# Will this change to a Trainium2 kernel pass its check?

The kernel runs 3 model parts in a row (jina, sd15, granite350) on the 8 cores of one Trainium2 chip. It is written with Tile and Bass and kept as a source tree under src/, which a build step joins into one file. The check builds it, runs it in the instruction-level simulator with the race detector on, and compares the outputs with a reference. The source before the change passes.

## The change

~~~diff
--- a/src/common/arena.py
+++ b/src/common/arena.py
@@ -10,11 +10,11 @@
     "granite_feed": (6, 12),
     "jina_rows": (33, 60),
     "jina_attn": (93, 66),
-    "granite_past": (93, 16),
-    "granite_wq": (109, 16),
-    "granite_wo": (125, 16),
-    "granite_wkv": (141, 8),
-    "sd15_rows": (149, 10),
+    "sd15_rows": (93, 10),
+    "granite_past": (103, 16),
+    "granite_wq": (119, 16),
+    "granite_wo": (135, 16),
+    "granite_wkv": (151, 8),
     "sd15_weights": (159, 30),
     "granite_values": (159, 16),
     "granite_rows": (176, 13),
--- a/src/common/consts.py
+++ b/src/common/consts.py
@@ -25,11 +25,12 @@
     ])
 def make(k):
     c = k.const
-    with Section(k, "consts", c.eye_f, c.eye, c.ones, *c.eps.values()) as s:
+    with Section(k, "consts", c.eye_f, c.eye, *c.eps.values()) as s:
+        d = s.dve(k.dve.memset(c.ones[:], 1.0))
+        s.out(s.DVE, d, c.ones)
         for t in c.raw:
             d = s.dve(k.dve.memset(t[:], 0.0))
             s.out(s.DVE, d, t)
-        s.dve(k.dve.memset(c.ones[:], 1.0))
         for e, t in c.eps.items():
             s.dve(k.dve.memset(t[:], e))
         s.dve(k.dve.tensor_copy(out=c.eye[:], in_=c.eye_f[:]))
--- a/src/common/stream.py
+++ b/src/common/stream.py
@@ -3,10 +3,12 @@
         self.k = k
         self.rings = {"sp": [k.tc.alloc_semaphore(f"load_sp{i}") for i in range(10)], "act": [k.tc.alloc_semaphore(f"load_act{i}") for i in range(6)]}
         self.turn = {"sp": 0, "act": 0}
-    def load(self, name, loads, queue="sp"):
+    def load(self, name, loads, queue="sp", after=None):
         ring, done, total, own = self.rings[queue], {}, {}, {}
         engine = {"sp": self.k.sp, "act": self.k.act}[queue]
         with self.k.tc.tile_critical(name=name, done=done):
+            if after is not None:
+                engine.keepalive_nop([engine.lower_ap(after[:])])
             for tensor, dst, src in loads:
                 if tensor.name not in own:
                     own[tensor.name] = ring[self.turn[queue] % len(ring)], tensor
@@ -18,6 +20,8 @@
                 engine.dma_start(out=dst, in_=src).then_inc(sem, 16)
                 total[sem] = total.get(sem, 0) + 16
             last = {}
+            if after is not None:
+                last[own[loads[0][0].name][0]] = [after]
             for sem, tensor in own.values():
                 last.setdefault(sem, []).append(tensor)
             for sem, tensors in last.items():
--- /dev/null
+++ b/src/common/warm.py
@@ -0,0 +1,8 @@
+from src.common.section import Section
+def warm(k, bank, n):
+    ones = k.const.ones
+    with Section(k, "warm", ones, bank) as s:
+        for _ in range(n):
+            last = k.pe.matmul(bank[:, 0:512], lhsT=ones[:], rhs=ones[:].unsqueeze(1).to_broadcast([128, 4, 128]), start=True, stop=True)
+        s.pe(last)
+
--- a/src/granite/attend.py
+++ b/src/granite/attend.py
@@ -42,10 +42,14 @@
         p = s.act(k.act.activation(out=t.p_new[:], in_=new, func=ACT.Exp, scale=SCALE))
         k.pe.wait_ge(s.ACT, a)
         n = s.pe(mm.acc(k, sums, ((c.ones[:, 0:64], t.pt[:, parity].rearrange("p b h -> p (b h)")) for parity in range(2))))
-        for i in range(PAIRS):
-            b, h = divmod(i, KV)
-            at = HEADS * b + 4 * h
-            last = mm.acc(k, mix[:, at : at + 4], ((t.values[i // 16][:, i % 16, 64 * x : 64 * x + 64], t.pt[:, x, b, 4 * h : 4 * h + 4]) for x in range(2)))
+        for x in range(2):
+            for i in range(PAIRS):
+                b, h = divmod(i, KV)
+                at = HEADS * b + 4 * h
+                last = k.pe.matmul(
+                    mix[:, at : at + 4], lhsT=t.values[i // 16][:, i % 16, 64 * x : 64 * x + 64], rhs=t.pt[:, x, b, 4 * h : 4 * h + 4],
+                    start=x == 0 and i == 0, stop=x == 1, skip_group_check=True,
+                )
         _normalize(k, s, n, p, s.pe(last), mix, sums)
 def _maxima(k, s, at, turned, rows):
     t = k.granite
--- a/src/granite/load.py
+++ b/src/granite/load.py
@@ -6,14 +6,12 @@
     return [(part, part[:], src[:, STEP * i : STEP * i + STEP, :]) for i, part in enumerate(parts)]
 def _weight(k, w, name):
     return w, w[:], k.ins[f"granite350_w_{name}"][:, :].rearrange(TILED, p=128)
-def past_keys(k):
-    k.stream.load("g_load_keys", _past(k, "k", k.granite.past))
-def projections(k):
+def past_keys(k, after):
+    k.stream.load("g_load_keys", _past(k, "k", k.granite.past), after=after)
+def past_values(k, after):
+    k.stream.load("g_load_values", _past(k, "v", k.granite.values), after=after)
+def weights(k, names, after):
     t = k.granite
-    k.stream.load("g_load_qkv", [_weight(k, w, x) for w, x in ((t.wq, "q"), (t.wk, "k"), (t.wv, "v"), (t.wo, "o"))])
-def past_values(k):
-    k.stream.load("g_load_values", _past(k, "v", k.granite.values))
-def feed(k):
-    t = k.granite
-    k.stream.load("g_load_feed", [_weight(k, w, x) for w, x in ((t.w_gate, "gate"), (t.w_up, "up"), (t.w_down, "down"))])
+    tensors = {"q": t.wq, "k": t.wk, "v": t.wv, "o": t.wo, "gate": t.w_gate, "up": t.w_up, "down": t.w_down}
+    k.stream.load("g_load_w", [_weight(k, tensors[x], x) for x in names], after=after)
 
--- a/src/jina/attend.py
+++ b/src/jina/attend.py
@@ -21,11 +21,11 @@
     slots = p.part.slots
     return [SimpleNamespace(p=p, i=i, slot=slot, c=c, b=(first + 3 * i + c) % 2) for i, slot in enumerate(slots) for c in range(3)]
 def scores(k, u, bank):
-    t, b, eye = k.jina, u.b, k.const.eye
+    t, b = k.jina, u.b
     rows = slice(64, 128) if u.c == 1 else slice(0, 64)
     q, key = (t.q_c, t.k_c) if u.c == 2 else (t.q_ab, t.k_ab)
     both = lambda ap: ap.rearrange("p (a j) -> p a j", a=2)
-    with Section(k, "j_scores", q, key, t.bias[u.c], t.s[b], t.low[b], t.sum[b], t.inv[b], eye) as s:
+    with Section(k, "j_scores", q, key, t.bias[u.c], t.s[b], t.low[b]) as s:
         for lo, hi in ((0, 512), (512, 768)):
             last = k.pe.matmul(bank[:, lo:hi], lhsT=q[rows, 128 * u.slot : 128 * u.slot + 128], rhs=key[rows, lo:hi], start=True, stop=True)
         n = s.pe(last)
@@ -37,16 +37,15 @@
         s.out(s.DVE, d, bank)
         k.act.wait_ge(s.DVE, d)
         a = s.act(k.act.activation(out=t.p[b][:], in_=t.s[b][:], func=ACT.Exp, bias=t.low[b][:], scale=-1.0, accum_out=t.sum[b][:]))
-        s.out(s.ACT, a, t.p[b])
-        k.dve.wait_ge(s.ACT, a)
+        s.out(s.ACT, a, t.p[b], t.sum[b])
+def turn(k, u):
+    t, b, b4, b5 = k.jina, u.b, k.ps.b4, k.ps.b5
+    with Section(k, "j_turn", t.pt[b], t.sum[b], t.inv[b], k.const.eye) as s:
+        at = lambda j: slice(128 * j, 128 * j + 128)
         d = s.dve(k.dve.reciprocal(out=t.inv[b][:], in_=t.sum[b][:]))
         k.dve.wait_ge(s.DVE, d)
-        d = s.dve(k.dve.tensor_scalar(out=t.diag[b][:], in0=eye[:], scalar1=t.inv[b][:], scalar2=None, op0=ALU.mult))
-        s.out(s.DVE, d, t.diag[b])
-def turn(k, u):
-    t, b, b4, b5 = k.jina, u.b, k.ps.b4, k.ps.b5
-    with Section(k, "j_turn", t.pt[b]) as s:
-        at = lambda j: slice(128 * j, 128 * j + 128)
+        d = s.dve(k.dve.tensor_scalar(out=t.diag[b][:], in0=k.const.eye[:], scalar1=t.inv[b][:], scalar2=None, op0=ALU.mult))
+        k.pe.wait_ge(s.DVE, d)
         for j in range(4):
             last = mm.turn(k, b4[:, at(j)], t.p[b][:, at(j)], t.diag[b][:])
         n = s.pe(last)
--- a/src/jina/plan.py
+++ b/src/jina/plan.py
@@ -14,6 +14,7 @@
         _feed(p, r)
     t.xo = r.place("j_xo", [96, D])
     t.xo_t = r.place("j_xo_t", [128, TILES, 96], F32)
+    t.y_s = r.place("s_y", [32, 640])
     return t
 def _attention(t, r):
     t.x = [r.place(f"j_x{i}", [128, D]) for i in range(6)]
--- a/src/jina/qkv.py
+++ b/src/jina/qkv.py
@@ -2,13 +2,14 @@
 from src.common import mm, vectors
 from src.common.section import Section
 ACT, ALU = mybir.ActivationFunctionType, mybir.AluOpType
+def turn(k):
+    t = k.jina
+    with Section(k, "j_turn_x", *t.x, t.x_t, k.const.eye, k.ps.P0, k.ps.P1) as s:
+        _turn(k, s)
 def project(k):
-    t, ps, eye = k.jina, k.ps, k.const.eye
-    used = (*t.x, t.x_t, t.wq, t.wk, t.wv, t.k_ab, t.k_c, t.q_ab, t.q_c, t.v, eye, k.const.vec[0], ps.P0, ps.P1, ps.b4, ps.b5, ps.b6, ps.b7)
+    t, ps = k.jina, k.ps
+    used = (t.x_t, t.wq, t.wk, t.wv, t.k_ab, t.k_c, t.q_ab, t.q_c, t.v, k.const.vec[0], ps.P0, ps.P1, ps.b4, ps.b5, ps.b6, ps.b7)
     with Section(k, "j_qkv", *used) as s:
-        free = _turn(k, s)
-        for sem, at in free[-2:]:
-            k.pe.wait_ge(sem, at)
         _project(k, s)
 def _turn(k, s):
     t, free = k.jina, []
@@ -26,7 +27,6 @@
         else:
             k.dve.wait_ge(s.PE, n)
             free.append((s.DVE, s.dve(k.dve.tensor_copy(out=dst, in_=src))))
-    return free
 def _features(k, ps, w, lo, hi, n):
     t = k.jina
     for a in range(0, n, 512):
--- a/src/schedule.py
+++ b/src/schedule.py
@@ -1,5 +1,6 @@
 from src.common import consts, exchange, ffn, norm, rows_out, vectors
 from src.common.ctx import Ctx
+from src.common.warm import warm
 from src.granite import attend as g_attend
 from src.granite import config as granite
 from src.granite import feed as g_feed
@@ -44,16 +45,18 @@
     consts.load_own(k)
     vectors.load(k, name(jina.VECTORS)[:3], "act")
     ffn.table(k, ffn.LOGS)
+    warm(k, k.ps.b7, 10)
     vectors.load(k, name(jina.VECTORS)[3:], "sp")
     k.dve.memset(k.jina.wo_c[64:128], 0.0)
     j_load.own(k)
     s_load.memory(k)
     vectors.load(k, name(sd15.VECTORS + granite.VECTORS), "sp")
-    s_load.weights(k)
+    s_load.attention(k)
     g_keys.shift_table(k)
     j_attend.bias_tiles(k)
     for p in (k.jina.crit, k.jina.rest):
         k.dve.memset(p.mix[:], 0.0)
+    j_qkv.turn(k)
     vectors.make(k, 0, k.ps.b7)
     j_qkv.project(k)
 def _jina(k):
@@ -62,41 +65,40 @@
     a, b, c = j_attend.scores, j_attend.turn, j_attend.mix
     u = j_attend.units(crit, 0) + j_attend.units(rest, 3)
     a(k, u[0], ps.P0), a(k, u[1], ps.P1), b(k, u[0]), a(k, u[2], ps.P0), c(k, u[0])
-    b(k, u[1]), a(k, u[3], ps.P1), c(k, u[1]), b(k, u[2]), c(k, u[2])
+    b(k, u[1]), c(k, u[1]), b(k, u[2]), c(k, u[2])
     exchange.scatter(k, crit.mix_in[:], crit.mix[:])
     j_mixer.own_rows(k)
-    b(k, u[3]), a(k, u[4], ps.P0), c(k, u[3])
+    a(k, u[3], ps.P0), b(k, u[3]), a(k, u[4], ps.P0), c(k, u[3])
+    s_load.feed(k, crit.mix_in)
     j_mixer.project(k, crit)
-    b(k, u[4]), a(k, u[5], ps.P0)
     norm.layer(k, j_mixer.job(k, crit, "a"))
     exchange.gather(k, crit.all[:], crit.x1_b[:].rearrange(FLAT))
     ffn.table(k, ffn.TANH)
     j_mixer.add_bias(k, crit)
-    c(k, u[4]), b(k, u[5]), a(k, u[6], ps.P0), c(k, u[5]), b(k, u[6]), a(k, u[7], ps.P0), c(k, u[6])
+    b(k, u[4]), a(k, u[5], ps.P0), c(k, u[4]), b(k, u[5]), a(k, u[6], ps.P0), c(k, u[5])
     banks = (ps.P1[:, 0:512], 0), (ps.P1[:, 512:1024], 1), (ps.b6[:], 2)
     ffn.whole(k, j_mixer.net(k, crit), (ps.P1, ps.b6), banks)
     ffn.table(k, ffn.LOGS)
     exchange.scatter(k, crit.sums[:], crit.all[:])
-    b(k, u[7]), a(k, u[8], ps.P0), c(k, u[7]), b(k, u[8]), c(k, u[8])
-    g_load.past_keys(k)
-    g_load.projections(k)
+    b(k, u[6]), a(k, u[7], ps.P0), c(k, u[6]), b(k, u[7]), a(k, u[8], ps.P0), c(k, u[7])
+    vectors.make(k, 1, ps.b4)
     j_mixer.total(k, crit)
     norm.layer(k, j_mixer.job(k, crit, "m"))
 def _sd15(k):
     t, ps, rest = k.sd15, k.ps, k.jina.rest
     every, sums = t.all[:, :, 0:160], t.sums[:, :, 0:160]
+    b, c, u = j_attend.turn, j_attend.mix, j_attend.units(rest, 3)
     net = j_mixer.net(k, rest)
-    vectors.make(k, 1, ps.b4)
-    g_keys.rotation(k)
     norm.layer(k, s_own.first_job(k, k.jina.crit.y_t))
     exchange.gather(k, every, t.h[:].rearrange(FLAT))
+    b(k, u[5]), c(k, u[5])
     exchange.scatter(k, rest.mix_in[:], rest.mix[:])
     s_own.residual(k, k.jina.crit.y_t)
     s_memory.make(k)
-    rows_out.turn(k, k.jina.crit.y_t, k.jina.crit.y, 6, 32, ps.P0)
+    g_keys.rotation(k)
     s_own.scores(k)
+    g_load.past_keys(k, t.qk)
     j_mixer.project(k, rest)
-    g_load.feed(k)
     s_own.values(k)
     exchange.scatter(k, sums, every)
     norm.layer(k, j_mixer.job(k, rest, "a"))
@@ -104,47 +106,59 @@
     exchange.gather(k, t.cross[:], t.pack[:])
     s_cross.total(k)
     norm.layer(k, s_cross.job(k, "c"))
+    ffn.table(k, ffn.TANH)
     s_cross.add_bias(k, "sd15_b_co")
-    g_keys.turn(k, 0)
-    s_cross.attend(k)
+    s_cross.scores(k)
+    g_load.weights(k, "qkv", t.cross_q)
+    ffn.part_gate(k, net, 0)
+    s_cross.values(k)
+    ffn.table(k, ffn.LOGS)
     s_cross.project(k)
+    ffn.part_up(k, net, 0)
     norm.layer(k, s_cross.job(k, "m"))
     exchange.gather(k, every, t.h[:].rearrange(FLAT))
     ffn.table(k, ffn.TANH)
     s_cross.add_bias(k, "sd15_b_down")
     j_mixer.add_bias(k, rest)
-    g_load.past_values(k)
-    ffn.part_gate(k, net, 0), ffn.part_up(k, net, 0)
+    g_keys.turn(k, 0), g_keys.turn(k, 1), g_keys.turn(k, 2), g_keys.turn(k, 3)
+    g_load.weights(k, "o", t.all)
     ffn.whole(k, s_feed.net(k), (ps.P1, ps.b6, ps.b7), ((ps.b7[:], 0), (ps.P1[:, 0:512], 0), (ps.P1[:, 512:1024], 1)))
     exchange.scatter(k, sums, every)
-    ffn.part_gate(k, net, 1), ffn.part_up(k, net, 1), ffn.part_gate(k, net, 2), ffn.part_up(k, net, 2)
+    ffn.part_gate(k, net, 1), ffn.part_up(k, net, 1)
     ffn.table(k, ffn.LOGS)
+    g_load.past_values(k, t.sums)
     s_feed.total(k)
 def _granite(k):
     t, ps, rest, crit = k.granite, k.ps, k.jina.rest, k.jina.crit
     every, sums = t.all[:, :, 0:128], t.sums[:, :, 0:128]
     net = j_mixer.net(k, rest)
-    for i in range(1, 8):
-        g_keys.turn(k, i)
     g_project.start(k, k.sd15.y_t)
     norm.rms(k, g_project.job(k, "a"))
+    g_keys.turn(k, 4), g_keys.turn(k, 5)
+    g_project.project(k)
+    ffn.table(k, ffn.TANH)
+    ffn.part_gate(k, net, 2), ffn.part_up(k, net, 2)
+    g_keys.turn(k, 6), g_keys.turn(k, 7)
+    g_load.weights(k, ("gate", "up", "down"), t.prod)
     for m in range(6):
         ffn.part_down(k, net, m)
     exchange.scatter(k, rest.sums[:], rest.all[:])
+    g_attend.attend(k)
+    ffn.table(k, ffn.LOGS)
+    rows_out.turn(k, crit.y_t, crit.y, 6, 32, ps.P0)
     rows_out.send(k, "j_crit", crit.y, 32, 768, k.outs[0][0:256, :])
     rows_out.turn(k, k.sd15.y_t, k.sd15.y, 5, 32, ps.P0)
-    g_project.project(k)
-    rows_out.send(k, "s", k.sd15.y, 32, 640, k.outs[1][:, :])
-    g_attend.attend(k)
-    j_mixer.total(k, rest)
-    norm.layer(k, j_mixer.job(k, rest, "m"))
     g_feed.out_project(k)
     norm.rms(k, g_project.job(k, "m"))
     exchange.gather(k, every, t.h[:].rearrange(FLAT))
     ffn.table(k, ffn.TANH)
-    rows_out.turn(k, rest.y_t, rest.y, 6, 64, ps.P0)
+    j_mixer.total(k, rest)
     ffn.whole(k, g_feed.net(k), (ps.P1, ps.b6, ps.b7), ((ps.b6[:], 0), (ps.b7[:], 0)))
     exchange.scatter(k, sums, every)
+    ffn.table(k, ffn.LOGS)
+    norm.layer(k, j_mixer.job(k, rest, "m"))
+    rows_out.turn(k, rest.y_t, rest.y, 6, 64, ps.P0)
+    rows_out.send(k, "s", k.sd15.y, 32, 640, k.outs[1][:, :])
     rows_out.send(k, "j_rest", rest.y, 64, 768, k.outs[0][256:768, :])
     g_feed.total(k)
     rows_out.turn(k, t.y_t, t.y, 8, 16, ps.P0)
--- a/src/sd15/cross.py
+++ b/src/sd15/cross.py
@@ -27,25 +27,29 @@
     t, bank = k.sd15, k.ps.P1
     with Section(k, "s_total_own", t.sums, t.x, k.const.eye, bank) as s:
         _added(k, s, bank[:, 0:FLAT], s.pe(ffn.total(k, t.sums[:, :, 0:FLAT], bank[:, 0:FLAT])))
-def attend(k):
+def _head(ap, h):
+    return ap[:, ROWS * h : ROWS * h + ROWS]
+def scores(k):
     t, ps = k.sd15, k.ps
     one, two = ps.P1[:, 0:512], ps.P1[:, 512:1024]
-    used = (t.h, t.wcq, t.cross, t.cross_q, t.cross_mix, t.p, t.pt, *t.diag, t.low, t.neg, t.sum, t.inv, k.const.eye, ps.P1, ps.b6)
-    with Section(k, "s_cross", *used) as s:
-        head = lambda ap, h: ap[:, ROWS * h : ROWS * h + ROWS]
+    with Section(k, "s_cross", t.h, t.wcq, t.cross, t.cross_q, t.low, t.neg, t.sum, t.inv, k.const.eye, ps.P1) as s:
         for h in range(HEADS):
-            last = mm.acc(k, head(one[0:WIDTH], h), ((t.wcq[:, f, WIDTH * h : WIDTH * h + WIDTH], t.h[:, f, :]) for f in range(TILES)))
+            last = mm.acc(k, _head(one[0:WIDTH], h), ((t.wcq[:, f, WIDTH * h : WIDTH * h + WIDTH], t.h[:, f, :]) for f in range(TILES)))
         n = s.pe(last)
         k.act.wait_ge(s.PE, n)
         a = s.act(k.act.copy(out=t.cross_q[:], in_=one[0:WIDTH, 0 : HEADS * ROWS]))
         k.pe.wait_ge(s.ACT, a)
         for h in range(HEADS):
             g, j = divmod(h, 4)
-            last = k.pe.matmul(two[32 * j : 32 * j + 32, MEM * g : MEM * g + MEM], lhsT=head(t.cross_q, h), rhs=t.cross[0:WIDTH, h, 0:MEM], start=True, stop=True, tile_position=(0, 32 * j))
+            last = k.pe.matmul(two[32 * j : 32 * j + 32, MEM * g : MEM * g + MEM], lhsT=_head(t.cross_q, h), rhs=t.cross[0:WIDTH, h, 0:MEM], start=True, stop=True, tile_position=(0, 32 * j))
         n = s.pe(last)
         a, d = softmax.rows(k, s, two[:, 0 : 2 * MEM].rearrange("p (g n) -> p g n", g=2), t.p[:, :, 0:MEM], t, 2, SCALE, n)
-        k.pe.wait_ge(s.ACT, a)
-        k.pe.wait_ge(s.DVE, d)
+        s.out(s.ACT, a, t.p)
+        s.out(s.DVE, d, *t.diag)
+def values(k):
+    t, ps = k.sd15, k.ps
+    mix = ps.P1[0:WIDTH, 0 : HEADS * ROWS]
+    with Section(k, "s_cross_values", t.cross, t.cross_mix, t.p, t.pt, *t.diag, ps.P1, ps.b6) as s:
         for g in range(2):
             last = mm.turn(k, ps.b6[:, 128 * g : 128 * g + 128], t.p[:, g, 0:MEM], t.diag[g][:])
         n = s.pe(last)
@@ -53,10 +57,10 @@
         a = s.act(k.act.copy(out=t.pt[:, 0], in_=ps.b6[:, 0:256]))
         k.pe.wait_ge(s.ACT, a)
         for h in range(HEADS):
-            last = k.pe.matmul(head(one[0:WIDTH], h), lhsT=t.cross[:, h, MEM : MEM + WIDTH], rhs=t.pt[:, 0, 32 * h : 32 * h + 32], start=True, stop=True)
+            last = k.pe.matmul(_head(mix, h), lhsT=t.cross[:, h, MEM : MEM + WIDTH], rhs=t.pt[:, 0, 32 * h : 32 * h + 32], start=True, stop=True)
         n = s.pe(last)
         k.act.wait_ge(s.PE, n)
-        s.act(k.act.copy(out=t.cross_mix[:], in_=one[0:WIDTH, 0 : HEADS * ROWS]))
+        s.act(k.act.copy(out=t.cross_mix[:], in_=mix))
 def project(k):
     t, bank = k.sd15, k.ps.P1
     with Section(k, "s_project", t.wco, t.cross_mix, t.x, bank) as s:
--- a/src/sd15/load.py
+++ b/src/sd15/load.py
@@ -4,14 +4,18 @@
     loads = [(t.mem, t.mem[:], ins["sd15_mem"][:, :])]
     loads += [(w, w[:], ins[f"sd15_w_{x}"][:, :].rearrange(TILED, p=128)) for w, x in ((t.wck, "ck"), (t.wcv, "cv"))]
     k.stream.load("s_load_memory", loads)
-def weights(k):
+def _weight(k, w, x):
+    return w, w[:], k.ins[f"sd15_w_{x}"][:, :].rearrange(TILED, p=128)
+def attention(k):
     t, ins = k.sd15, k.ins
-    weight = lambda w, x: (w, w[:], ins[f"sd15_w_{x}"][:, :].rearrange(TILED, p=128))
-    down = ins["sd15_w_down"]
     k.stream.load("s_load", [
-        weight(t.wq, "q"), weight(t.wk, "k"), weight(t.wv, "v"), (t.wo, t.wo[:], ins["sd15_w_o"][:, :]),
-        weight(t.wcq, "cq"), (t.wco, t.wco[:], ins["sd15_w_co"][:, :].rearrange("(h e) c -> e h c", h=8)),
-        weight(t.w_gate, "gate"), weight(t.w_up, "up"),
+        _weight(k, t.wq, "q"), _weight(k, t.wk, "k"), _weight(k, t.wv, "v"), (t.wo, t.wo[:], ins["sd15_w_o"][:, :]),
+        _weight(k, t.wcq, "cq"), (t.wco, t.wco[:], ins["sd15_w_co"][:, :].rearrange("(h e) c -> e h c", h=8)),
+    ])
+def feed(k, after):
+    t, down = k.sd15, k.ins["sd15_w_down"]
+    k.stream.load("s_load_feed", [
+        _weight(k, t.w_gate, "gate"), _weight(k, t.w_up, "up"),
         (t.w_down, t.w_down[:, 0:2, :], down[0:256, :].rearrange(TILED, p=128)), (t.w_down, t.w_down[0:64, 2, :], down[256:320, :]),
-    ])
+    ], after=after)
 
--- a/src/sd15/plan.py
+++ b/src/sd15/plan.py
@@ -2,7 +2,7 @@
 from src.common.arena import F32
 from src.sd15.config import D, HEADS, KEYS, MEM, ROWS, TILES, WIDTH
 def place(arena, jina):
-    t = SimpleNamespace(all=jina.crit.all, sums=jina.crit.sums, big=jina.crit.big, hid=jina.crit.hid, y=jina.crit.y)
+    t = SimpleNamespace(all=jina.crit.all, sums=jina.crit.sums, big=jina.crit.big, hid=jina.crit.hid, y=jina.y_s)
     w = arena.region("sd15_weights")
     t.wcq, t.wco = w.place("s_wcq", [128, TILES, D]), w.place("s_wco", [WIDTH, HEADS, D])
     t.wq, t.wk, t.wv = (w.place(f"s_w{x}", [128, TILES, WIDTH]) for x in "qkv")
~~~

## Review

The diff moves sd15_rows to offset 93 in src/common/arena.py and shifts the four granite regions up by 10, so memory sharing between model parts is the first hazard. Which regions overlap after the move, in what units, and does the arena check anything between regions?

~~~text
$ cat -n src/common/arena.py | sed -n '1,70p'
1	from types import SimpleNamespace
2	from concourse import mybir
3	F32, BF16 = mybir.dt.float32, mybir.dt.bfloat16
4	SIZE = 207 * 1024
5	BANK = 512
6	KB = 1024
7	MAP = {
8	    "const": (0, 6),
9	    "jina_weights": (6, 27),
10	    "granite_feed": (6, 12),
11	    "jina_rows": (33, 60),
12	    "jina_attn": (93, 66),
13	    "granite_past": (93, 16),
14	    "granite_wq": (109, 16),
15	    "granite_wo": (125, 16),
16	    "granite_wkv": (141, 8),
17	    "sd15_rows": (149, 10),
18	    "sd15_weights": (159, 30),
19	    "granite_values": (159, 16),
20	    "granite_rows": (176, 13),
21	    "granite_rotation": (205, 2),
22	    "granite_keys": (189, 16),
23	    "sd15_memory": (189, 6),
24	}
25	class Region:
26	    def __init__(self, arena, start, size):
27	        self.arena, self.start, self.size, self.used = arena, start, size, 0
28	    def place(self, name, shape, dtype=BF16):
29	        nbytes = 4 if dtype == F32 else 2
30	        for n in shape[1:]:
31	            nbytes *= n
32	        at = self.used
33	        self.used = -(-(at + nbytes) // 32) * 32
34	        assert self.used <= self.size, f"{name}: {self.used} bytes, the region has {self.size}"
35	        return self.arena.nc.alloc_sbuf_tensor_at(name, list(shape), dtype, offset=self.arena.base + self.start + at)
36	class Arena:
37	    def __init__(self, nc):
38	        self.nc = nc
39	        self.base = -(-nc.sbuf_base // 32) * 32
40	        nc.alloc_sbuf_tensor("arena", [128, SIZE], mybir.dt.uint8)
41	        self.ps = SimpleNamespace()
42	        for i in range(2):
43	            setattr(self.ps, f"P{i}", nc.alloc_psum_tensor(f"P{i}", [128, 2 * BANK], F32))
44	        for i in range(4, 8):
45	            setattr(self.ps, f"b{i}", nc.alloc_psum_tensor(f"b{i}", [128, BANK], F32))
46	        self.consts = self.region("const")
47	    def region(self, name, skip=0):
48	        start, size = (int(n * KB) for n in MAP[name])
49	        assert start + size <= SIZE, name
50	        return Region(self, start + skip, size - skip)
~~~

The map is in KB with a size check per region, none between regions: sd15_rows now covers 93 to 103 inside jina_attn (93 to 159) where it covered 149 to 159. Which Jina attention tiles, and in which order, does src/jina/plan.py place from offset 93, and does s_y, as its hunk in the diff places it, have a separate place in the Jina rows?

~~~text
$ cat -n src/jina/plan.py | sed -n '1,70p'
1	from types import SimpleNamespace
2	from src.common.arena import F32
3	from src.jina.config import CRIT, D, HIDDEN, REST, TILES
4	def place(arena):
5	    t = SimpleNamespace(crit=SimpleNamespace(part=CRIT), rest=SimpleNamespace(part=REST))
6	    _attention(t, arena.region("jina_attn"))
7	    w = arena.region("jina_weights")
8	    t.wo_ab, t.wo_c = (w.place(f"j_wo_{x}", [128, 4, D]) for x in ("ab", "c"))
9	    t.w_gate, t.w_up = (w.place(f"j_w_{x}", [128, TILES, HIDDEN]) for x in ("gate", "up"))
10	    t.w_down = w.place("j_w_down", [128, HIDDEN // 128, D])
11	    r = arena.region("jina_rows")
12	    for p in (t.crit, t.rest):
13	        _rows(p, r)
14	        _feed(p, r)
15	    t.xo = r.place("j_xo", [96, D])
16	    t.xo_t = r.place("j_xo_t", [128, TILES, 96], F32)
17	    return t
18	def _attention(t, r):
19	    t.x = [r.place(f"j_x{i}", [128, D]) for i in range(6)]
20	    t.x_t = r.place("j_x_t", [128, TILES, D])
21	    t.wq, t.wk, t.wv = (r.place(f"j_w{x}", [128, TILES, 192]) for x in "qkv")
22	    t.gap = r.place("j_gap", [128, 2, 640], F32)
23	    t.slope = r.place("j_slope", [128, 3], F32)
24	    t.slope_b = r.place("j_slope_b", [128, 3])
25	    t.bias = [r.place(f"j_bias{c}", [128, 2, 640], F32) for c in range(3)]
26	    t.k_ab, t.k_c = r.place("j_k_ab", [128, D]), r.place("j_k_c", [64, D])
27	    t.q_ab, t.q_c = r.place("j_q_ab", [128, 384]), r.place("j_q_c", [64, 384])
28	    t.v = r.place("j_v", [128, 6, 192])
29	    t.s = [r.place(f"j_s{i}", [128, D], F32) for i in range(2)]
30	    t.p = [r.place(f"j_p{i}", [128, D]) for i in range(2)]
31	    t.pt = [r.place(f"j_pt{i}", [128, D]) for i in range(2)]
32	    t.diag = [r.place(f"j_diag{i}", [128, 128]) for i in range(2)]
33	    t.low, t.sum, t.inv = ([r.place(f"j_{x}{i}", [128, 1], F32) for i in range(2)] for x in ("low", "sum", "inv"))
34	def _rows(p, r):
35	    n, rows = p.part.name, p.part.rows
36	    p.mix = r.place(f"j_mix_{n}", [128, 8, rows])
37	    p.mix_in = r.place(f"j_mix_in_{n}", [128, 8, rows])
38	    p.x1 = r.place(f"j_x1_{n}", [128, TILES, rows], F32)
39	    p.x1_b = r.place(f"j_x1_b_{n}", [128, TILES, rows])
40	    p.all = r.place(f"j_all_{n}", [128, 8, TILES * rows])
41	    p.sums = r.place(f"j_sums_{n}", [128, 8, TILES * rows])
42	    p.y_t = r.place(f"j_y_t_{n}", [128, TILES, rows])
43	    p.y = r.place(f"j_y_{n}", [rows, D])
44	    p.z, p.c, p.w = (r.place(f"j_{x}_{n}", [128, TILES, rows], F32) for x in "zcw")
45	    p.z_b, p.q = (r.place(f"j_{x}_{n}", [128, TILES, rows]) for x in ("z_b", "q"))
46	    p.r = r.place(f"j_r_{n}", [128, 2, rows], F32)
47	def _feed(p, r):
48	    n, rows = p.part.name, p.part.count
49	    p.big = [[r.place(f"j_f{i}{j}_{n}", [128, rows], F32) for i in range(3)] for j in range(2 if rows == 256 else 1)]
50	    p.hid = [r.place(f"j_hid{m}_{n}", [128, rows]) for m in range(3)]
~~~

Placement lines give Jina j_x0 to j_x5 the first 9216 bytes of jina_attn, then j_x_t up to byte 18432; sd15_rows now lies over j_x0 to j_x5 and the head of j_x_t. j_y_crit and s_y have separate places. Which tiles does the place function of src/sd15/plan.py put in sd15_rows, and what else there shares Jina tiles?

~~~text
$ cat -n src/sd15/plan.py | sed -n '1,50p'
1	from types import SimpleNamespace
2	from src.common.arena import F32
3	from src.sd15.config import D, HEADS, KEYS, MEM, ROWS, TILES, WIDTH
4	def place(arena, jina):
5	    t = SimpleNamespace(all=jina.crit.all, sums=jina.crit.sums, big=jina.crit.big, hid=jina.crit.hid, y=jina.crit.y)
6	    w = arena.region("sd15_weights")
7	    t.wcq, t.wco = w.place("s_wcq", [128, TILES, D]), w.place("s_wco", [WIDTH, HEADS, D])
8	    t.wq, t.wk, t.wv = (w.place(f"s_w{x}", [128, TILES, WIDTH]) for x in "qkv")
9	    t.wo = w.place("s_wo", [WIDTH, D])
10	    t.w_gate, t.w_up = (w.place(f"s_w_{x}", [128, TILES, 320]) for x in ("gate", "up"))
11	    t.w_down = w.place("s_w_down", [128, 3, D])
12	    m = arena.region("sd15_memory")
13	    t.mem, t.mem_t = m.place("s_mem", [128, 768]), m.place("s_mem_t", [128, 6, 128])
14	    t.wck, t.wcv = (m.place(f"s_wc{x}", [128, 6, WIDTH]) for x in "kv")
15	    t.pack = m.place("s_pack", [128, MEM + WIDTH])
16	    t.cross = arena.consts.place("s_cross", [128, 8, MEM + WIDTH])
17	    _rows(t, arena.region("sd15_rows"))
18	    return t
19	def _rows(t, r):
20	    t.x = r.place("s_x", [128, TILES, ROWS], F32)
21	    t.c, t.w = (r.place(f"s_{x}", [128, TILES, ROWS], F32) for x in "cw")
22	    t.h, t.q, t.z_b, t.y_t = (r.place(f"s_{x}", [128, TILES, ROWS]) for x in ("h", "q", "z_b", "y_t"))
23	    t.r = r.place("s_r", [128, 2, ROWS], F32)
24	    t.qk, t.v_t = r.place("s_qk", [WIDTH, 2 * KEYS]), r.place("s_v_t", [WIDTH, KEYS])
25	    t.v = r.place("s_v", [128, 2, WIDTH])
26	    t.p, t.pt = r.place("s_p", [128, 2, KEYS]), r.place("s_pt", [128, 2, KEYS])
27	    t.diag = [r.place(f"s_diag{i}", [128, 128]) for i in range(2)]
28	    t.low, t.neg, t.sum, t.inv = (r.place(f"s_{x}", [128, 2], F32) for x in ("low", "neg", "sum", "inv"))
29	    t.mix = r.place("s_mix", [WIDTH, KEYS])
30	    t.cross_q, t.cross_mix = (r.place(f"s_cross_{x}", [WIDTH, HEADS * ROWS]) for x in ("q", "mix"))
~~~

The SD15 rows s_x through s_cross_mix start at jina_attn offset 0, so j_x tiles and the head of j_x_t give way to them; the other sharing that file names, once the diff gives y the tile y_s, is the Jina crit all, sums, big and hid. How does Section record the tiles it is given, with out as used by consts.py in the diff?

~~~text
$ grep -rnE '.*' src/common/section.py
1:class Section:
2:    def __init__(self, k, name, *used):
3:        self.used, self.ended, self.done, self.total = used, [], {}, {}
4:        self.PE, self.ACT, self.DVE, self.POOL = k.sems
5:        self._body = k.tc.tile_critical(name=name, done=self.done)
6:    def __enter__(self):
7:        self._body.__enter__()
8:        return self
9:    def __exit__(self, kind, *rest):
10:        if kind is None:
11:            for sem, n in self.total.items():
12:                self.done.setdefault((sem, n), []).extend(t[:] for t in self.used)
13:        return self._body.__exit__(kind, *rest)
14:    def out(self, sem, count, *tensors):
15:        self.done.setdefault((sem, count), []).extend(t[:] for t in tensors)
16:    def _count(self, sem, inst):
17:        inst.then_inc(sem, 1)
18:        self.total[sem] = self.total.get(sem, 0) + 1
19:        return self.total[sem]
20:    def pe(self, inst):
21:        return self._count(self.PE, inst)
22:    def act(self, inst):
23:        return self._count(self.ACT, inst)
24:    def dve(self, inst):
25:        return self._count(self.DVE, inst)
26:    def pool(self, inst):
27:        return self._count(self.POOL, inst)
~~~

Section passes done to tile_critical, filed by semaphore and count, and used tiles are filed at the final totals. Whether an access outside done, or one to a different tensor at the same address, is ordered depends on tile_critical: which docs lines define done?

~~~text
$ grep -rnE 'tile_critical|done=|alloc_sbuf_tensor_at|pending.zero|zero_region|skip_group_check' docs
(library or docs, not printed)
~~~

The matches name docs/trainium-docs/programming-models/02-tile.md lines 118 to 160 for sections, done, and aliases of placed tensors, and docs/trainium-docs/memories/02-psum.md lines 126 to 156 for bank-wide clearing by start. Following done from the Section class: what does Tile order at section edges, and what about the listed values is left to the kernel?

~~~text
$ cat -n docs/trainium-docs/programming-models/02-tile.md | sed -n '116,172p'
(library or docs, not printed)
~~~

Lines 147 to 170 show that, with done=, Tile treats tensors that alloc_sbuf_tensor_at put on shared bytes under different names like one tensor at section edges, and that listing true values is left to the kernel. Thus the moved rows need traced order, and lists must be right. In src/jina/attend.py, do turn and mix list p, pt, diag and their banks only once their last instruction has counted?

~~~text
$ cat -n src/jina/attend.py | sed -n '19,78p'
19	    return slice(256 - 128 * slot, 640 - 128 * slot)
20	def units(p, first):
21	    slots = p.part.slots
22	    return [SimpleNamespace(p=p, i=i, slot=slot, c=c, b=(first + 3 * i + c) % 2) for i, slot in enumerate(slots) for c in range(3)]
23	def scores(k, u, bank):
24	    t, b, eye = k.jina, u.b, k.const.eye
25	    rows = slice(64, 128) if u.c == 1 else slice(0, 64)
26	    q, key = (t.q_c, t.k_c) if u.c == 2 else (t.q_ab, t.k_ab)
27	    both = lambda ap: ap.rearrange("p (a j) -> p a j", a=2)
28	    with Section(k, "j_scores", q, key, t.bias[u.c], t.s[b], t.low[b], t.sum[b], t.inv[b], eye) as s:
29	        for lo, hi in ((0, 512), (512, 768)):
30	            last = k.pe.matmul(bank[:, lo:hi], lhsT=q[rows, 128 * u.slot : 128 * u.slot + 128], rhs=key[rows, lo:hi], start=True, stop=True)
31	        n = s.pe(last)
32	        k.dve.wait_ge(s.PE, n)
33	        d = s.dve(k.dve.tensor_tensor_reduce(
34	            out=both(t.s[b][:]), in0=both(bank[:, 0:768]), in1=t.bias[u.c][:, :, window(u.slot)],
35	            scale=-1.0, scalar=3.0e38, op0=ALU.add, op1=ALU.min, accum_out=t.low[b][:],
36	        ))
37	        s.out(s.DVE, d, bank)
38	        k.act.wait_ge(s.DVE, d)
39	        a = s.act(k.act.activation(out=t.p[b][:], in_=t.s[b][:], func=ACT.Exp, bias=t.low[b][:], scale=-1.0, accum_out=t.sum[b][:]))
40	        s.out(s.ACT, a, t.p[b])
41	        k.dve.wait_ge(s.ACT, a)
42	        d = s.dve(k.dve.reciprocal(out=t.inv[b][:], in_=t.sum[b][:]))
43	        k.dve.wait_ge(s.DVE, d)
44	        d = s.dve(k.dve.tensor_scalar(out=t.diag[b][:], in0=eye[:], scalar1=t.inv[b][:], scalar2=None, op0=ALU.mult))
45	        s.out(s.DVE, d, t.diag[b])
46	def turn(k, u):
47	    t, b, b4, b5 = k.jina, u.b, k.ps.b4, k.ps.b5
48	    with Section(k, "j_turn", t.pt[b]) as s:
49	        at = lambda j: slice(128 * j, 128 * j + 128)
50	        for j in range(4):
51	            last = mm.turn(k, b4[:, at(j)], t.p[b][:, at(j)], t.diag[b][:])
52	        n = s.pe(last)
53	        k.act.wait_ge(s.PE, n)
54	        a = s.act(k.act.copy(out=t.pt[b][:, 0:512], in_=b4[:]))
55	        for j in range(2):
56	            last = mm.turn(k, b5[:, at(j)], t.p[b][:, at(4 + j)], t.diag[b][:])
57	        n = s.pe(last)
58	        s.out(s.PE, n, t.p[b], t.diag[b])
59	        k.dve.wait_ge(s.PE, n)
60	        d = s.dve(k.dve.tensor_copy(out=t.pt[b][:, 512:768], in_=b5[:, 0:256]))
61	        s.out(s.ACT, a, b4)
62	        s.out(s.DVE, d, b5)
63	def mix(k, u):
64	    t, b, p, bank = k.jina, u.b, u.p, k.ps.b7
65	    with Section(k, "j_mix", t.v, *([k.const.vec[0], p.mix] if u.c == 2 else [])) as s:
66	        rows = slice(64, 128) if u.c == 1 else slice(0, 64)
67	        out = bank[0:64, 128:256] if u.c == 2 else bank[rows, 0:128]
68	        n = s.pe(mm.acc(k, out, ((t.v[:, j, 64 * u.c : 64 * u.c + 64], t.pt[b][:, 128 * j : 128 * j + 128]) for j in range(6))))
69	        s.out(s.PE, n, t.pt[b])
70	        if u.c < 2:
71	            return s.out(s.PE, n, bank)
72	        half = p.part.half
73	        blocks = 128 // half
74	        dst = p.mix[:, blocks * u.i : blocks * (u.i + 1), :]
75	        view = lambda rows, at: bank[0:rows, at : at + 128].rearrange("p (s i) -> p s i", i=half)
76	        k.act.wait_ge(s.PE, n)
77	        s.act(k.act.activation(out=dst[:, :, 0:half], in_=view(128, 0), func=ACT.Identity, bias=vectors.column(k, "jina_b_v", 0, 128)))
78	        a = s.act(k.act.activation(out=dst[0:64, :, half : 2 * half], in_=view(64, 128), func=ACT.Identity, bias=vectors.column(k, "jina_b_v", 1, 64)))
~~~

Turn lists p and diag at its last matmul count, and its section total covers pt; mix keeps units c 0 and 1 in b7 until c 2 is read, and that matters, because the diff now puts vectors.make, total and two norm.layer calls between c(u[7]) and c(u[8]). Which lines of src write banks b4 to b7, P0 or P1?

~~~text
$ grep -rnE '\bps\b?.*\b(b[4-7]|P[01])\b|bank = |bank=|to_broadcast|"b[4-7]"' src
src/schedule.py:57:    vectors.make(k, 0, k.ps.b7)
src/schedule.py:64:    a(k, u[0], ps.P0), a(k, u[1], ps.P1), b(k, u[0]), a(k, u[2], ps.P0), c(k, u[0])
src/schedule.py:65:    b(k, u[1]), a(k, u[3], ps.P1), c(k, u[1]), b(k, u[2]), c(k, u[2])
src/schedule.py:68:    b(k, u[3]), a(k, u[4], ps.P0), c(k, u[3])
src/schedule.py:70:    b(k, u[4]), a(k, u[5], ps.P0)
src/schedule.py:75:    c(k, u[4]), b(k, u[5]), a(k, u[6], ps.P0), c(k, u[5]), b(k, u[6]), a(k, u[7], ps.P0), c(k, u[6])
src/schedule.py:76:    banks = (ps.P1[:, 0:512], 0), (ps.P1[:, 512:1024], 1), (ps.b6[:], 2)
src/schedule.py:77:    ffn.whole(k, j_mixer.net(k, crit), (ps.P1, ps.b6), banks)
src/schedule.py:80:    b(k, u[7]), a(k, u[8], ps.P0), c(k, u[7]), b(k, u[8]), c(k, u[8])
src/schedule.py:89:    vectors.make(k, 1, ps.b4)
src/schedule.py:96:    rows_out.turn(k, k.jina.crit.y_t, k.jina.crit.y, 6, 32, ps.P0)
src/schedule.py:118:    ffn.whole(k, s_feed.net(k), (ps.P1, ps.b6, ps.b7), ((ps.b7[:], 0), (ps.P1[:, 0:512], 0), (ps.P1[:, 512:1024], 1)))
src/schedule.py:135:    rows_out.turn(k, k.sd15.y_t, k.sd15.y, 5, 32, ps.P0)
src/schedule.py:145:    rows_out.turn(k, rest.y_t, rest.y, 6, 64, ps.P0)
src/schedule.py:146:    ffn.whole(k, g_feed.net(k), (ps.P1, ps.b6, ps.b7), ((ps.b6[:], 0), (ps.b7[:], 0)))
src/schedule.py:150:    rows_out.turn(k, t.y_t, t.y, 8, 16, ps.P0)
src/common/norm.py:8:    return ap.unsqueeze(1).to_broadcast([128, j.tiles, j.n])
src/common/vectors.py:19:            loads.append((raw, raw[at : at + 1, :].rearrange("a (i w) -> a i w", w=32), src[:, :].unsqueeze(1).to_broadcast([1, 4, 32])))
src/common/vectors.py:40:    return k.const.vec[tile][:, at : at + count].unsqueeze(2).to_broadcast([128, count, n])
src/common/ffn.py:49:    banks = (ps.P1[:, 0:512], ps.P1[:, 512:1024], ps.b6[:])
src/common/ffn.py:87:    with Section(k, "ffn_gate", net.every, net.gate, g, q, u, vectors.tile_of(k, f"{net.name}_b_gate"), k.ps.P0) as s:
src/common/ffn.py:88:        gate = k.ps.P0[:, 0:512]
src/common/ffn.py:91:    with Section(k, "ffn_up", net.every, net.up, *net.tmp[m % len(net.tmp)], net.hid[m], vectors.tile_of(k, f"{net.name}_b_up"), k.ps.b4) as s:
src/common/ffn.py:92:        up = k.ps.b4[:]
src/common/ffn.py:95:    bank = (k.ps.b4, k.ps.b5)[m % 2]
src/jina/mixer.py:8:    return (k.ps.P1, k.ps.b6) if p.part.first == 0 else (k.ps.P0, k.ps.b5)
src/jina/mixer.py:10:    t, bank, eye = k.jina, k.ps.P1, k.const.eye
src/jina/mixer.py:39:        z=p.z[:], z_b=p.z_b[:], src=(p.z, p.z_b), bank=banks(k, p)[1], t=p, tiles=TILES, n=p.part.rows, dim=D,
src/jina/attend.py:47:    t, b, b4, b5 = k.jina, u.b, k.ps.b4, k.ps.b5
src/jina/attend.py:64:    t, b, p, bank = k.jina, u.b, u.p, k.ps.b7
src/jina/qkv.py:7:    used = (*t.x, t.x_t, t.wq, t.wk, t.wv, t.k_ab, t.k_c, t.q_ab, t.q_c, t.v, eye, k.const.vec[0], ps.P0, ps.P1, ps.b4, ps.b5, ps.b6, ps.b7)
src/jina/qkv.py:16:        bank = (k.ps.P0, k.ps.P1)[i % 2]
src/jina/qkv.py:39:    n = s.pe(_features(k, ps.P0, t.wk, 0, 128, 768))
src/jina/qkv.py:41:    s.dve(k.dve.tensor_scalar(out=t.k_ab[:], in0=ps.P0[:, 0:768], scalar1=col("jina_b_k", 0, 128), scalar2=None, op0=ALU.add))
src/jina/qkv.py:42:    n = s.pe(_features(k, ps.b4, t.wq, 0, 128, 384))
src/jina/qkv.py:44:    q = s.dve(k.dve.tensor_scalar(out=t.q_ab[:], in0=ps.b4[:, 0:384], scalar1=col("jina_b_q", 0, 128), scalar2=0.125, op0=ALU.add, op1=ALU.mult))
src/jina/qkv.py:45:    n = s.pe(_features(k, ps.P1, t.wk, 128, 192, 768))
src/jina/qkv.py:47:    s.act(k.act.activation(out=t.k_c[:], in_=ps.P1[0:64, 0:768], func=ACT.Identity, bias=col("jina_b_k", 1, 64)))
src/jina/qkv.py:48:    n = s.pe(_features(k, ps.b5, t.wq, 128, 192, 384))
src/jina/qkv.py:50:    s.dve(k.dve.tensor_scalar(out=t.q_c[:], in0=ps.b5[0:64, 0:384], scalar1=col("jina_b_q", 1, 64), scalar2=0.125, op0=ALU.add, op1=ALU.mult))
(76 lines in all)
~~~

In the lines shown, src/jina/mixer.py gives crit jobs P1 and b6, away from b7, and vectors.make names b4; 36 of the 76 matches, with sd15 and granite, were cut off. Which bank does s_own.first_job hand to norm.layer while b7 holds the two unread mixes, and which banks do the other sections of src/sd15/own.py, between which the diff sets rest parts, use?

~~~text
$ grep -rnE 'P[01]|b[4-7]\b|bank|^def |Section\(|SimpleNamespace' src/sd15/own.py
1:from types import SimpleNamespace
7:def first_job(k, y0):
10:    return SimpleNamespace(
11:        z=rows, z_b=rows, src=(y0,), bank=k.ps.b6, t=t, tiles=TILES, n=ROWS, dim=D, gain="sd15_g_a", bias="sd15_b_a", eps=EPS,
14:def residual(k, y0):
16:    with Section(k, "s_residual", y0, t.x, k.const.vec[1]) as s:
18:def _every(k):
20:def scores(k):
22:    used = (t.all, t.wq, t.wk, t.wv, t.qk, t.v_t, t.low, t.neg, t.sum, t.inv, k.const.eye, ps.P1, ps.b6)
23:    one, two = ps.P1[:, 0:512], ps.P1[:, 512:1024]
24:    with Section(k, "s_scores", *used) as s:
35:            last = k.pe.matmul(ps.b6[:, KEYS * i : KEYS * i + KEYS], lhsT=t.qk[:, 128 * i : 128 * i + 128], rhs=t.qk[:, KEYS : 2 * KEYS], start=True, stop=True)
37:        a, d = softmax.rows(k, s, ps.b6[:].rearrange("p (g n) -> p g n", g=2), t.p[:], t, 2, SCALE, n)
40:def values(k):
42:    used = (t.all, t.wo, t.v_t, t.v, t.p, t.pt, *t.diag, t.mix, k.const.eye, ps.P1, ps.b6, ps.b7)
43:    one, two = ps.P1[:, 0:512], ps.P1[:, 512:1024]
44:    with Section(k, "s_values", *used) as s:
46:            last = mm.turn(k, ps.b7[:, WIDTH * i : WIDTH * i + WIDTH], t.v_t[:, 128 * i : 128 * i + 128], k.const.eye[0:WIDTH, 0:WIDTH])
49:        s.act(k.act.copy(out=t.v[:].rearrange("p i e -> p (i e)"), in_=ps.b7[:, 0 : 2 * WIDTH]))
50:        for i, bank in enumerate((one, two)):
52:                last = mm.turn(k, bank[:, 128 * g : 128 * g + 128], t.p[:, g, 128 * i : 128 * i + 128], t.diag[g][:])
62:        mix = ps.b7[0:WIDTH, 0:KEYS]
67:        for bank, tiles in ((one, (0, 1)), (two, (2, 3)), (ps.b6[:], (4,))):
69:                last = k.pe.matmul(bank[:, KEYS * j : KEYS * j + KEYS], lhsT=t.wo[:, 128 * m : 128 * m + 128], rhs=t.mix[:], start=True, stop=True)
71:            dst, src = every[:, tiles[0] : tiles[-1] + 1], bank[:, 0 : KEYS * len(tiles)].rearrange("p (m r i) -> p m r i", m=len(tiles), r=8)
~~~

src/sd15/own.py line 11 hands norm.layer b6, and b7 appears there first at line 42, in the used tuple of values, traced after c(u[8]). Next come the diff's Granite regions and reordered mix matmuls: which tiles does Granite borrow from Jina rows (crit.y_t and crit.y are now read late), and which banks hold mix and sums?

~~~text
$ grep -rnE 'place\(|SimpleNamespace\(|jina|mix\b.*= |sums = |new = |mm\.acc\(k, (sums|new)' src/granite
src/granite/feed.py:22:    return SimpleNamespace(
src/granite/project.py:9:    return SimpleNamespace(
src/granite/project.py:43:        new = t.k_new[:].rearrange("p b h -> p (b h)").unsqueeze(2).to_broadcast([64, 64, 4])
src/granite/plan.py:4:def place(arena, jina):
src/granite/plan.py:5:    t = SimpleNamespace(all=jina.crit.all, sums=jina.crit.sums, big=jina.crit.big, hid=jina.crit.hid)
src/granite/plan.py:6:    t.wq = arena.region("granite_wq").place("g_wq", [128, TILES, D])
src/granite/plan.py:8:    t.wk, t.wv = (w.place(f"g_w{x}", [128, TILES, 256]) for x in "kv")
src/granite/plan.py:10:    t.w_gate, t.w_up = (f.place(f"g_w_{x}", [128, TILES, 256]) for x in ("gate", "up"))
src/granite/plan.py:11:    t.w_down = f.place("g_w_down", [128, 2, D])
src/granite/plan.py:13:    cut = lambda r, x: [r.place(f"g_{x}{i}", [128, PAIRS // 4, 128]) for i in range(4)]
src/granite/plan.py:17:    t.wo = arena.region("granite_wo").place("g_wo", [128, TILES, D])
src/granite/plan.py:19:    t.rot, t.shift = r.place("g_rot", [128, 128]), r.place("g_shift", [128, 128], F32)
src/granite/plan.py:20:    t.q2 = r.place("g_q2", [128, 2, B, HEADS])
src/granite/plan.py:24:    t.x, t.w = (r.place(f"g_{x}", [128, TILES, B], F32) for x in "xw")
src/granite/plan.py:25:    t.q, t.h, t.mix, t.y_t = (r.place(f"g_{x}", [128, TILES, B]) for x in ("q", "h", "mix", "y_t"))
src/granite/plan.py:26:    t.r = r.place("g_r", [128, 2, B], F32)
src/granite/plan.py:27:    t.qkv = r.place("g_qkv", [128, 12, B])
src/granite/plan.py:28:    t.k_new, t.v_new = (r.place(f"g_{x}_new", [64, B, KV], F32) for x in "kv")
src/granite/plan.py:29:    t.prod = r.place("g_prod", [64, B * HEADS])
src/granite/plan.py:30:    t.st, t.pt = r.place("g_st", [128, 512]), r.place("g_pt", [128, 2, B, HEADS])
src/granite/plan.py:31:    t.diag = [r.place(f"g_diag{i}", [128, 128]) for i in range(2)]
src/granite/plan.py:32:    t.low, t.high = r.place("g_low", [128, 2], F32), r.place("g_high", [128, 2])
src/granite/plan.py:33:    t.p_new, t.inv, t.add = (r.place(f"g_{x}", [64, B * HEADS], F32) for x in ("p_new", "inv", "add"))
src/granite/plan.py:34:    t.y = r.place("g_y", [B, D])
src/granite/attend.py:10:    mix, sums = ps.P1[0:64, 0:COLS], ps.P1[0:64, 768:1024]
src/granite/attend.py:44:        n = s.pe(mm.acc(k, sums, ((c.ones[:, 0:64], t.pt[:, parity].rearrange("p b h -> p (b h)")) for parity in range(2))))
~~~

src/granite/plan.py line 5 borrows crit.all, sums, big and hid, neither crit.y nor crit.y_t; src/granite/attend.py line 10 puts mix in P1 columns below COLS and sums at 768 to 1024. Following norm.layer in the diff and line 8 of its file: which job tiles are written, and does any bank besides j.bank appear while b7 is held?

~~~text
$ cat -n src/common/norm.py | sed -n '1,62p'
1	from concourse import mybir
2	from src.common import mm, vectors
3	from src.common.section import Section
4	ACT, ALU = mybir.ActivationFunctionType, mybir.AluOpType
5	def _sums(k, ps, x, tiles):
6	    return mm.acc(k, ps, ((k.const.ones[:], x[:, m, :]) for m in range(tiles)))
7	def _wide(ap, j):
8	    return ap.unsqueeze(1).to_broadcast([128, j.tiles, j.n])
9	def center(k, j):
10	    t, mean = j.t, j.bank[:, 0 : j.n]
11	    with Section(k, "center", *j.src, t.c, t.w, t.q, j.bank, k.const.ones, vectors.tile_of(k, j.gain)) as s:
12	        p = s.pe(_sums(k, mean, j.z_b, j.tiles))
13	        k.dve.wait_ge(s.PE, p)
14	        d = s.dve(k.dve.scalar_tensor_tensor(out=t.c[:], in0=_wide(mean, j), scalar=-1.0 / j.dim, in1=j.z, op0=ALU.mult, op1=ALU.add))
15	        k.act.wait_ge(s.DVE, d)
16	        s.act(k.act.activation(out=t.q[:], in_=t.c[:], func=ACT.Square))
17	        k.dve.wait_ge(s.DVE, d)
18	        s.dve(k.dve.tensor_tensor(out=t.w[:], in0=t.c[:], in1=vectors.columns(k, j.gain, j.tiles, j.n), op=ALU.mult))
19	def _inverse(k, s, j, at=None):
20	    t, var = j.t, j.bank[:, 0 : j.n]
21	    if at:
22	        k.pe.wait_ge(s.ACT, at)
23	    p = s.pe(_sums(k, var, t.q, j.tiles))
24	    k.act.wait_ge(s.PE, p)
25	    a = s.act(k.act.activation(out=t.r[:, 0], in_=var, func=ACT.Ln, bias=k.const.eps[j.eps][:], scale=1.0 / j.dim))
26	    k.act.wait_ge(s.ACT, a)
27	    return s.act(k.act.activation(out=t.r[:, 1], in_=t.r[:, 0], func=ACT.Exp, scale=-0.5))
28	def finish(k, j):
29	    t = j.t
30	    with Section(k, "finish", t.w, t.q, t.r, t.c, j.bank, k.const.ones, k.const.eps[j.eps], vectors.tile_of(k, j.bias)) as s:
31	        a = _inverse(k, s, j)
32	        k.dve.wait_ge(s.ACT, a)
33	        d = s.dve(k.dve.tensor_tensor(out=t.c[:], in0=t.w[:], in1=_wide(t.r[:, 1], j), op=ALU.mult))
34	        k.dve.wait_ge(s.DVE, d)
35	        for out, tensor in j.outs:
36	            d = s.dve(k.dve.tensor_tensor(out=out, in0=t.c[:], in1=vectors.columns(k, j.bias, j.tiles, j.n), op=ALU.add))
37	            s.out(s.DVE, d, tensor)
38	def layer(k, j):
39	    center(k, j)
40	    finish(k, j)
41	def rms(k, j):
42	    t = j.t
43	    with Section(k, "rms", *j.src, t.w, t.q, t.r, j.bank, k.const.ones, k.const.eps[j.eps], vectors.tile_of(k, j.gain)) as s:
44	        a = s.act(k.act.activation(out=t.q[:], in_=j.z, func=ACT.Square))
45	        d = s.dve(k.dve.tensor_tensor(out=t.w[:], in0=j.z, in1=vectors.columns(k, j.gain, j.tiles, j.n), op=ALU.mult))
46	        a = _inverse(k, s, j, a)
47	        k.dve.wait_ge(s.ACT, a)
48	        k.dve.wait_ge(s.DVE, d)
49	        (out, tensor), = j.outs
50	        d = s.dve(k.dve.tensor_tensor(out=out, in0=t.w[:], in1=_wide(t.r[:, 1], j), op=ALU.mult))
51	        s.out(s.DVE, d, tensor)
~~~

src/common/norm.py writes c, w, q, r and the job outs, with j.bank as its lone PSUM, so b7 keeps the units c 0 and c 1. Last, warm.py in the diff gives a three-dimensional broadcast rhs against a flat bank, and stream.py calls keepalive_nop and lower_ap on SP: which library lines check those operand shapes and define those calls?

~~~text
$ grep -rnE 'def (keepalive_nop|lower_ap|matmul)\b|assert.*\b(rhs|lhsT|moving)\b|\brhs\.(shape|free|ndim|size|num)|rhs_free|free_size\(\).*(rhs|moving)' lib/concourse
(library or docs, not printed)
~~~

The matches point to stubs at lines 177, 364 and 720 of lib/concourse/bass_primitives_rust.pyi, showing the calls exist, but no shape rule, so the broadcast operand of warm stays open. Memory and release-count hazards that were followed close on the lines read; for the bank hazard, the body of total was not read. Does the changed kernel pass the check, as those lines indicate?

## Verdict

1. The change splits sections, delays turn and mix of u[8], moves sd15_rows to 93 KB, and gates loads on tiles.
2. Heaviest risk: norm.layer (norm.py:9-18) writes SD15 c, w and q before u[8]'s turn and mix. At 149 KB the SD15 rows would cover j_p, j_pt and j_diag (plan.py:18-33). At 93 KB they cover j_x and the head of j_x_t, whose use in the qkv hunk is traced earlier. 02-tile.md:154 orders aliases at section edges. Closed.
3. b7 holds c 0 and c 1 of the last group (attend.py:63-75) across total and two norms. Those norms use j.bank: b6 for crit (mixer.py:8, 39) and for first_job (own.py:11); vectors.make gets b4. Closed, except that the body of total was not read.
4. turn now makes diag: PE waits for DVE, and p and diag are released at the last PE count (attend.py:58). sum is released after Exp and listed by turn. Closed.
5. Granite mix: P1 columns from 0, sums from 768 (granite/attend.py:10). A start clears has-written bits of one bank on the partition quadrants it writes, so x=0 overwrites and x=1 adds. Likely closed.
6. Granite borrows crit.all, sums, big and hid (granite/plan.py:5), not crit.y_t, so the late turn of crit rows reads intact data.
7. Open: warm's operand shape, the exchange code, and SP blocking on the awaited tiles. Each awaited tile is likely produced without later SP work, so these weigh less.

Forecast: passes.

## The check

~~~text
tile_stack_jina_sd15_granite350.py: 35 modules, 1406 lines
Relative error of output 0 in the simulator: 3.980e-03
Relative error of output 1 in the simulator: 7.099e-03
Relative error of output 2 in the simulator: 7.398e-03
1 passed
~~~

## What the pass rests on

The kernel passed with output errors 3.980e-03, 7.099e-03 and 7.398e-03, so the closed hazards held, though a pass does not show which choice held them. The offset of sd15_rows is put back to 149 KB with all calls left in their new order. Does the first norm of SD15 then destroy what the turn of u[8] reads?

The offset 93 KB for sd15_rows guards j_p0, the exponentials of u[8], which are read by turn only after norm.layer of s_own.first_job. With the rows at 149 KB, center writes s_w and s_q and finish writes s_h on bytes of j_p0. Tile orders these aliases in traced order, so neither a race nor a cycle is expected: PE in turn of u[8] should read bytes last written through an SD15 tensor. Granite weights would also cover the rows at 149 KB, but those loads come later.

~~~diff
--- a/src/common/arena.py
+++ b/src/common/arena.py
@@ -10,7 +10,7 @@
     "granite_feed": (6, 12),
     "jina_rows": (33, 60),
     "jina_attn": (93, 66),
-    "sd15_rows": (93, 10),
+    "sd15_rows": (149, 10),
     "granite_past": (103, 16),
     "granite_wq": (119, 16),
     "granite_wo": (135, 16),
~~~

Likely a bad read in the simulator: the PE matmul of mm.turn in j_turn for u[8] should read j_p0 and find bytes last written through s_w, potentially conflicting; the race detector should not be named, and no deadlock is expected.

~~~text
tile_stack_jina_sd15_granite350.py: 35 modules, 1406 lines
E   concourse.bass_interp.WorkerFailure: Worker process crashed during simulation: 1 (exit code 1), 2 (exit code 1), 3 (exit code 1), 4 (exit code 1), 5 (exit code 1), 6 (exit code 1), 7 (exit code 1)
E   Worker 1 raised RuntimeError: Attempt to read data for sbuf tensor timed_kernel/j_p0_127 (id: 40) accessed memory that's potentially conflicting with
E     - timed_kernel/s_w_207 (debug: Some(OpDebugInfo(OpDebugInfoData { op_name: None, tensorizer_id: None, filename: Some("tile_stack_jina_sd15_granite350.py"), lineno: Some(38), bass_funcname: Some("common_arena__Region.place"), kernel_name: Some("test_tile_stack_jina_sd15_granite350:timed_kernel"), 
E    [len(self.mem_ids) = 182]
E   caused by RuntimeError: in instruction I-1267: OpDebugInfo(OpDebugInfoData { op_name: None, tensorizer_id: None, filename: Some("tile_stack_jina_sd15_granite350.py"), lineno: Some(188), bass_funcname: Some("common_mm__turn"), kernel_name: Some("test_tile_stack_jina_sd15_granite350:timed_kernel"), 
E   (The other workers' errors are in this exception's `raised`, and on stderr.)
1 failed
~~~

## Why

The change traces the turn of u[8] after norm.layer of s_own.first_job, so j_p0 has to outlive that norm. In src/common/arena.py, sd15_rows moves from 149 to 93 KB, off j_p0 and onto j_x0 to j_x5 and the head of j_x_t, which j_qkv.turn and j_qkv.project use earlier in the trace. With only that offset put back, the run failed: worker 1 reported mm.turn reading j_p0 on bytes potentially conflicting with s_w, which center in src/common/norm.py writes. That run bears out the offset; no run isolates the b7 mixes, the awaited loads or warm. SD15 rows on bytes of j_p0 held in the source before, with that turn traced before the first SD15 norm, and failed with it traced after; rows off j_p0 held with the later turn.

Read before the verdict: src/common/arena.py:1-70, src/jina/plan.py:1-70, src/sd15/plan.py:1-50, docs/trainium-docs/programming-models/02-tile.md:116-172, src/jina/attend.py:19-78, src/common/norm.py:1-62.
